# Will this change to a Trainium2 kernel pass its check?

The kernel runs 3 model parts in a row (wan, longf, mobilellm) on the 8 cores of one Trainium2 chip. It is written with Tile and Bass and kept as a source tree under src/, which a build step joins into one file. The check builds it, runs it in the instruction-level simulator with the race detector on, and compares the outputs with a reference. The source before the change passes.

## The change

~~~diff
--- a/src/common/rows.py
+++ b/src/common/rows.py
@@ -2,7 +2,9 @@
 OWN = 80
 def turn_rows(kit, s, dsts, src, banks, ready):
     pe = s.pe
-    for j, dst in enumerate(dsts):
+    for j in range(len(ready)):
+        dst, at = (dsts[j], 0) if len(dsts) > 1 else (dsts[0], 3 * j)
+        out = dst[:, at:at + 3, :]
         p = kit.bank16(banks[j])[:, 0:3 * OWN]
         pe.after(s.dve, ready[j])
         for f in range(3):
@@ -10,7 +12,7 @@
         line = s.act if j % 2 else s.dve
         line.after(pe, pe.did(last))
         view = p.rearrange("p (a b) -> p a b", a=3)
-        line.did(line.engine.activation(dst[:], view, ACT.Copy) if line is s.act else line.engine.tensor_copy(dst[:], view))
+        line.did(line.engine.activation(out, view, ACT.Copy) if line is s.act else line.engine.tensor_copy(out, view))
         s.finish(line, dst, kit.ps[banks[j] // 2])
 def wide_block(src, at, rows=128):
     return src[0:rows, at:at + 128]
--- a/src/longf/rows.py
+++ b/src/longf/rows.py
@@ -110,7 +110,7 @@
         rsqrt(s, st[:, 19:20], st[:, 18:19], "eps6", 1.0 / 1152)
         dve.after(act)
         ready = [dve.did(nc.vector.tensor_scalar(out=sb["m_y"][:, cut], in0=sb["y1"][:, cut], scalar1=st[:, 19:20], scalar2=None, op0=ALU.mult)) for cut in (slice(0, 384), slice(384, 768))]
-        turn_rows(kit, s, [sb["m_ys0"], sb["m_ys1"]], sb["m_y"], (2, 3), ready)
+        turn_rows(kit, s, [sb["m_ys"]], sb["m_y"], (2, 3), ready)
         s.finish(dve, sb["y1"], sb["l_z"], sb["l_x1"], sb["l_gm"], sb["l_bm"], sb["l_stat"], sb["m_y"], kit.ps[0])
         s.finish(act, sb["l_sq"], sb["eps5"], sb["eps6"], sb["y1"])
         s.finish(pe, sb["l_hid"], sb["ident"], sb["ones_sq"], sb["l_brow"], sb["m_y"], sb["heat"], kit.ps[2])
--- a/src/mobilellm/attention.py
+++ b/src/mobilellm/attention.py
@@ -22,10 +22,11 @@
     nc, sb = kit.nc, kit.sb
     with section(kit, "mobilellm projections") as s:
         pe, dve, act = s.pe, s.dve, s.act
-        warm(kit, s, 7, 28)
+        warm(kit, s, 7, 24)
+        copied = []
         for f in range(6):
-            dve.did(nc.vector.tensor_copy(sb["m_xt"][:, f, :, :], token_major(sb[f"m_yt{f // 3}"][:])[:, f % 3, :, :]))
-        pe.after(dve)
+            line, dst, src = (dve, act)[f % 2], sb["m_xt"][:, f, :, :], token_major(sb["m_yt"][:])[:, f, :, :]
+            copied.append((line, line.did(nc.scalar.activation(dst, src, ACT.Copy) if line is act else nc.vector.tensor_copy(dst, src))))
         x = sb["m_xt"][:].rearrange("p f r u -> p f (r u)")
         free, ends = {}, []
         turns = (("m_qa", 0, 128), ("m_k", 256, 128), ("m_qb", 128, 64))
@@ -41,6 +42,8 @@
                 pe.after(dve, free[i - 2])
             at = C.FIRST + 128 * i
             for k in range(C.KT):
+                if i == 0 and k < 6:
+                    pe.after(*copied[k])
                 last = nc.tensor.matmul(p, lhsT=x[:, k % 6, at:at + 128], rhs=sb["m_wqkv"][:, k, :], start=k == 0, stop=k == C.KT - 1)
             act.after(pe, pe.did(last))
             n = act.did(nc.scalar.activation(sb["m_v"][:, i, :], p[:, 256:320], ACT.Copy))
@@ -59,8 +62,8 @@
             else:
                 dve.did(nc.vector.tensor_scalar(out=sb[name][:], in0=src, scalar1=C.SCALE, scalar2=None, op0=ALU.mult))
             s.finish(line, sb[name], kit.ps[(4 + j) // 2])
-        s.finish(dve, sb["m_ra"], sb["m_rb"], sb["m_rot"], sb["m_cos2"], sb["m_sin2"], sb["m_yt0"], sb["m_yt1"], sb["m_xt"], kit.ps[0])
-        s.finish(act, sb["m_v"], kit.ps[0])
+        s.finish(dve, sb["m_ra"], sb["m_rb"], sb["m_rot"], sb["m_cos2"], sb["m_sin2"], sb["m_yt"], sb["m_xt"], kit.ps[0])
+        s.finish(act, sb["m_v"], kit.ps[0], sb["m_yt"], sb["m_xt"])
         s.finish(pe, sb["m_xt"], sb["m_wqkv"], sb["m_rot"], sb["ident"], sb["heat"], kit.ps[3])
 def unit(kit, n):
     sb, (i, h) = kit.sb, divmod(n, 3)
--- a/src/mobilellm/config.py
+++ b/src/mobilellm/config.py
@@ -9,15 +9,15 @@
     ("m_wqkv", [128, KT, 320], BF, "l_up", "m_qkv"), ("m_wffn", [128, KT, 768], BF, "l_out", "m_up"),
     ("m_cos", [128, 4, 32], BF, "l_o", "l_up"), ("m_sin", [128, 4, 32], BF, "l_o", "l_up"),
     ("m_cos2", [128, 4, 64], BF, "l_up", "m_qkv"), ("m_sin2", [128, 4, 64], BF, "l_up", "m_qkv"),
-    ("m_y", [OWN, 768], BF, "l_down", "l_down"), *((f"m_ys{j}", [128, 3, OWN], BF, "l_down", "m_in") for j in range(2)), *((f"m_yt{j}", [128, 8, 3, OWN], BF, "l_down", "m_qkv") for j in range(2)),
+    ("m_y", [OWN, 768], BF, "l_down", "l_down"), ("m_ys", [128, 6, OWN], BF, "l_down", "m_in"), ("m_yt", [128, 8, 6, OWN], BF, "l_down", "m_qkv"),
     ("m_xt", [128, 6, 8, OWN], BF, "m_qkv", "m_qkv"),
     ("m_ra", [128, 2, 256], BF, "m_qkv", "m_qkv"), ("m_rb", [128, 2, 256], BF, "m_qkv", "m_qkv"), ("m_rot", [128, 4, 6, 64], BF, "m_qkv", "m_qkv"),
     ("m_qa", [128, T], BF, "m_qkv", "m_attn"), ("m_qb", [64, T], BF, "m_qkv", "m_attn"), ("m_k", [128, T], BF, "m_qkv", "m_attn"),
     ("m_v", [128, 4, 64], BF, "m_qkv", "m_attn"),
     ("m_mix", [128, 2, 640], BF, "l_up", "m_o"), ("m_mix_all", [128, 16 * OWN + 48], BF, "m_attn", "m_o"),
-    ("m_x1", [OWN, D], F32, "m_o", "m_out"), ("m_sq", [OWN, D], BF, "m_o", "m_o"), ("m_h", [OWN, D], BF, "m_o", "m_o"), *((f"m_hs{j}", [128, 3, OWN], BF, "m_o", "m_up") for j in range(3)),
-    *((f"m_ht{j}", [128, 8, 3, OWN], BF, "m_o", "m_up") for j in range(3)), ("m_sg", [128, 3, T], BF, "m_up", "m_up"), ("m_hid", [128, 3, T], BF, "m_up", "m_down"),
-    *((f"m_part{j}", [128, 3, 640], BF, "m_down", "m_out") for j in range(3)), *((f"m_part_all{j}", [128, 24 * OWN + 48], BF, "m_down", "m_out") for j in range(3)),
+    ("m_x1", [OWN, D], F32, "m_o", "m_out"), ("m_sq", [OWN, D], BF, "m_o", "m_o"), ("m_h", [OWN, D], BF, "m_o", "m_o"), ("m_hs", [128, KT, OWN], BF, "m_o", "m_up"),
+    ("m_ht", [128, 8, KT, OWN], BF, "m_o", "m_up"), ("m_sg", [128, 3, T], BF, "m_up", "m_up"), ("m_hid", [128, 3, T], BF, "m_up", "m_down"),
+    *((f"m_part{j}", [128, 8, 3, OWN], BF, "m_down", "m_out") for j in range(3)), *((f"m_part_all{j}", [128, 24 * OWN + 48], BF, "m_down", "m_out") for j in range(3)),
     *((f"y2_{c}", [OWN, 384], BF, "m_out", "m_out") for c in range(3)), *((f"y2_all{c}", [OWN, 8, 384], BF, "m_out", "m_out") for c in range(3)),
 ]
 def loads(kit):
--- a/src/mobilellm/enter.py
+++ b/src/mobilellm/enter.py
@@ -16,7 +16,7 @@
         s.finish(s.dve, sb["m_cos"], sb["m_sin"], sb["m_cos2"], sb["m_sin2"], sb["m_mix"])
 def spread(kit):
     flat = lambda x, dims: x[:].rearrange(f"{dims} f u -> {dims} (f u)")
-    gather(kit, [(flat(kit.sb[f"m_yt{j}"], "p r"), flat(kit.sb[f"m_ys{j}"], "p")) for j in range(2)], "R p f -> S p R f")
+    gather(kit, [(flat(kit.sb["m_yt"], "p r"), flat(kit.sb["m_ys"], "p"))], "R p f -> S p R f")
 def fold_attention(kit):
     sb = kit.sb
     with section(kit, "mobilellm gain a") as s:
--- a/src/mobilellm/rows.py
+++ b/src/mobilellm/rows.py
@@ -36,18 +36,18 @@
         rsqrt(s, st[:, 4:5], st[:, 3:4], "eps6", 1.0 / C.D)
         dve.after(act)
         ready = [dve.did(nc.vector.tensor_scalar(out=sb["m_h"][:, cut(c)], in0=sb["m_x1"][:, cut(c)], scalar1=st[:, 4:5], scalar2=None, op0=ALU.mult)) for c in range(3)]
-        turn_rows(kit, s, [sb[f"m_hs{j}"] for j in range(3)], sb["m_h"], (3, 4, 5), ready)
+        turn_rows(kit, s, [sb["m_hs"]], sb["m_h"], (3, 4, 5), ready)
         s.finish(dve, sb["m_x1"], sb["y1"], sb["l_stat"], sb["m_h"], kit.ps[0], kit.ps[1])
         s.finish(act, sb["m_sq"], sb["m_x1"], sb["eps6"])
         s.finish(pe, sb["m_mix_all"], sb["m_h"], sb["ident"], sb["heat"], kit.ps[3])
     flat = lambda x, dims: x[:].rearrange(f"{dims} f u -> {dims} (f u)")
-    gather(kit, [(flat(sb[f"m_ht{j}"], "p r"), flat(sb[f"m_hs{j}"], "p")) for j in range(3)], "R p f -> S p R f")
+    gather(kit, [(flat(sb["m_ht"], "p r"), flat(sb["m_hs"], "p"))], "R p f -> S p R f")
 def up(kit):
     nc, sb = kit.nc, kit.sb
     with section(kit, "mobilellm up") as s:
         pe, dve, act = s.pe, s.dve, s.act
         freed = {}
-        warm(kit, s, 4, 24)
+        warm(kit, s, 4, 20)
         for m in range(3):
             banks = [kit.bank(2 * (m % 2) + a) for a in range(2)]
             if m >= 2:
@@ -55,8 +55,8 @@
             for a in range(2):
                 for lo, hi in ((0, 32), (32, 512)):
                     for k in range(C.KT):
-                        w, x = sb["m_wffn"][:, k, 384 * a + 128 * m:384 * a + 128 * m + 128], sb[f"m_ht{k // 3}"]
-                        rhs = x[:, 1, k % 3, 48:80] if hi == 32 else x[:, 2:8, k % 3, :]
+                        w, x = sb["m_wffn"][:, k, 384 * a + 128 * m:384 * a + 128 * m + 128], sb["m_ht"]
+                        rhs = x[:, 1, k, 48:80] if hi == 32 else x[:, 2:8, k, :]
                         last = nc.tensor.matmul(banks[a][:, lo:hi], lhsT=w, rhs=rhs, start=k == 0, stop=k == C.KT - 1)
                 n = pe.did(last)
                 if a == 0:
@@ -66,12 +66,12 @@
             dve.after(act)
             freed[m] = dve.did(nc.vector.tensor_tensor(out=sb["m_hid"][:, m, :], in0=banks[1], in1=sb["m_sg"][:, m, :], op=ALU.mult))
         s.finish(dve, sb["m_hid"], sb["m_sg"], kit.ps[0], kit.ps[1])
-        s.finish(pe, sb["heat"], kit.ps[2], sb["ident"], sb["m_wffn"], *(sb[f"m_ht{j}"] for j in range(3)))
+        s.finish(pe, sb["heat"], kit.ps[2], sb["ident"], sb["m_wffn"], sb["m_ht"])
 def down(kit):
     nc, sb = kit.nc, kit.sb
     with section(kit, "mobilellm down") as s:
         pe, dve, act = s.pe, s.dve, s.act
-        zeroed = {j: s.pool.did(nc.gpsimd.memset(sb[f"m_part{j}"][:, :, 0:C.FIRST], 0.0)) for j in range(3)}
+        zeroed = {j: s.pool.did(nc.gpsimd.memset(sb[f"m_part{j}"][:, 0:2, :, :], 0.0)) for j in range(3)}
         for j in range(3):
             pad(s, s.pool, sb[f"m_part_all{j}"])
         w = [s.weights(f"m_down{i}") for i in range(2)]
@@ -82,9 +82,11 @@
                 pe.after(*freed[m - 4])
             for k in range(3):
                 last = nc.tensor.matmul(p, lhsT=w[k // 2][:, k % 2, 128 * m:128 * m + 128], rhs=sb["m_hid"][:, k, :], start=k == 0, stop=k == 2)
-            line, out = (act, dve)[m % 2], sb[f"m_part{m // 3}"][:, m % 3, C.FIRST:]
+            line, out = (act, dve)[m % 2], sb[f"m_part{m // 3}"][:, :, m % 3, :]
             line.after(pe, pe.did(last))
-            freed[m] = (line, line.did(nc.scalar.activation(out, p, ACT.Copy) if line is act else nc.vector.tensor_copy(out, p)))
+            line.after(s.pool, zeroed[m // 3])
+            for dst, src in ((out[:, 1, 48:80], p[:, 0:32]), (out[:, 2:8, :], p[:, 32:512].rearrange("p (r u) -> p r u", u=OWN))):
+                freed[m] = (line, line.did(nc.scalar.activation(dst, src, ACT.Copy) if line is act else nc.vector.tensor_copy(dst, src)))
             s.finish(line, sb[f"m_part{m // 3}"], n=freed[m][1])
         for j in range(3):
             s.finish(s.pool, sb[f"m_part{j}"], n=zeroed[j])
@@ -93,8 +95,8 @@
         s.finish(act, kit.ps[2], kit.ps[3])
         s.finish(dve, kit.ps[2], kit.ps[3])
         s.finish(pe, sb["m_hid"])
-    dst = [sb[f"m_part_all{j}"][:, 0:24 * OWN].rearrange("p (r m u) -> p r m u", r=8, u=OWN) for j in range(3)]
-    scatter(kit, [(dst[j], sb[f"m_part{j}"][:]) for j in range(3)], "R p m (S u) -> S p R m u")
+    dst = [sb[f"m_part_all{j}"][:, 0:24 * OWN].rearrange("p (r f) -> p r f", r=8) for j in range(3)]
+    scatter(kit, [(dst[j], sb[f"m_part{j}"][:].rearrange("p s m u -> p s (m u)")) for j in range(3)], "R p S f -> S p R f")
 def total(kit):
     nc, sb = kit.nc, kit.sb
     with section(kit, "mobilellm total") as s:
--- a/src/schedule.py
+++ b/src/schedule.py
@@ -37,19 +37,19 @@
     nc = kit.nc
     consts.build(kit)
     begin(kit)
-    mod.first(kit)
+    norm.measure(kit)
     small_loads(kit)
-    nc.scalar.preload_act_table_set(EXP_SET)
     norm.run(kit)
     norm.rope_tables(kit)
     qkv.queries(kit)
     qkv.keys(kit)
     qkv.values(kit)
+    mod.second(kit)
     qkv.turned_keys(kit)
     qkv.turned_queries(kit)
     late_loads(kit)
+    mod.spread(kit)
     w_attention.run(kit)
-    mod.spread(kit)
     output.run(kit)
     query.run(kit)
     cross.run(kit)
--- a/src/wan/config.py
+++ b/src/wan/config.py
@@ -18,8 +18,8 @@
     ("cond_row", [1, 384], BF, "w_mod", "w_mod"), ("cond", [128, 3], BF, "w_mod", "w_attn"),
     ("vec_rows", [90, 128], BF, "w_mod", "w_mod"), ("vecs", [128, 90], F32, "w_mod", "w_up"),
     ("mod_a", [128, 12], F32, "w_mod", "w_mod"), ("mod_a_row", [12, 128], F32, "w_mod", "w_ln"), ("mod_a_rows", [12, 8, 128], F32, "w_mod", "w_ln"),
-    ("mod_b", [128, 24], F32, "w_qkv", "w_qkv"), ("mod_b_row", [24, 128], F32, "w_qkv", "w_attn"), ("mod_b_rows", [24, 8, 128], F32, "w_qkv", "w_mix"),
-    ("gate_rows", [12, 2, 128], BF, "w_mix", "w_o"),
+    ("mod_b", [128, 24], F32, "w_qkv", "w_qkv"), ("mod_b_row", [24, 128], F32, "w_qkv", "w_attn"), ("mod_b_rows", [24, 8, 128], F32, "w_qkv", "w_attn"),
+    ("gate_rows", [12, 2, 128], BF, "w_qkv", "w_attn"),
     ("mod", [128, 72], F32, "w_mod", "w_co"),
     ("mem", [128, D], BF, "w_mod", "w_qkv"), ("mem_t", [128, KT, 128], BF, "w_qkv", "w_qkv"),
     ("mk", [128, G], BF, "w_qkv", "w_qkv"), ("memkv", [128, 6, 128], BF, "w_qkv", "w_attn"),
@@ -41,7 +41,7 @@
     ("prob", [128, 3, 1024], BF, "w_attn", "m_attn"), ("prob_t", [128, 3, 1024], BF, "w_attn", "m_attn"),
     ("diag", [128, 3, 128], BF, "w_attn", "m_attn"), ("att_stat", [128, 16], F32, "w_attn", "m_attn"),
     *((f"mix{h}", [128, 8, 64], BF, "w_attn", "w_mix") for h in range(3)), *((f"mix_all{h}", [128, 8, 64], BF, "w_attn", "w_o") for h in range(3)),
-    ("x_own", [128, D], BF, "w_qkv", "w_o"), ("gate2", [128, D], BF, "w_mix", "w_o"), ("gate5", [128, D], BF, "w_mix", "w_down"),
+    ("x_own", [128, D], BF, "w_qkv", "w_o"), ("gate2", [128, D], BF, "w_attn", "w_o"), ("gate5", [128, D], BF, "w_attn", "w_down"),
     ("x1", [128, D], F32, "w_o", "w_co"), ("x1_b", [128, D], BF, "w_o", "w_o"), *((f"x1_t{c}", [128, 4, 128], BF, "w_o", "w_cq") for c in range(3)),
     ("q2", [128, D], BF, "w_cq", "w_cq"), *((f"q2_t{c}", [128, 4, 128], BF, "w_cq", "w_cross") for c in range(3)), ("cq", [128, 4], F32, "w_cq", "w_cross"),
     ("p2", [128, H, 256], BF, "w_cross", "w_cross"), ("p2_t", [128, 2 * H, 128], BF, "w_cross", "w_cross"),
--- a/src/wan/mod.py
+++ b/src/wan/mod.py
@@ -34,27 +34,29 @@
             out = psum[:, n * t:n * t + n]
             last = kit.nc.tensor.matmul(out, lhsT=rows[:, 2 * g + t, :], rhs=kit.sb["ident_f"][0:n, 0:n], start=g == 0, stop=g == 3)
     return s.pe.did(last)
-def first(kit):
-    nc, sb = kit.nc, kit.sb
-    with section(kit, "wan modulation a") as s:
-        pe, dve, act = s.pe, s.dve, s.act
-        cond, vecs = kit.bank(7)[:, 0:3], kit.bank16(6)[:, 0:90]
-        for k in range(3):
-            last = nc.tensor.matmul(cond[:, k:k + 1], lhsT=sb["cond_row"][0:1, k * 128:k * 128 + 128], rhs=sb["ones_sq"][0:1, 0:1], start=True, stop=True)
-        act.after(pe, pe.did(last))
-        act.did(nc.scalar.activation(sb["cond"][:], cond, ACT.Silu))
-        pe.did(nc.tensor.transpose(vecs, sb["vec_rows"][:, :], sb["ident"][0:90, 0:90]))
-        dve.after(pe)
-        dve.did(nc.vector.tensor_copy(sb["vecs"][:], vecs))
-        s.finish(dve, sb["vecs"])
-        pe.after(act)
-        cols, rows = kit.bank(5)[:, 0:12], kit.bank(4)[0:12, 0:128]
-        partial(kit, s, ["w_mod_a0", "w_mod_a1"], 2, 12, cols)
-        rows_out(kit, s, sb["mod_a"][:], cols, sb["mod_a_row"][:], rows)
-        s.finish(dve, sb["mod_a"], sb["mod_a_row"], kit.ps[3], kit.ps[2])
-        s.finish(pe, sb["cond_row"], sb["vec_rows"], sb["cond"], sb["ident"], sb["ident_f"], sb["ones_sq"])
-        s.finish(act, kit.ps[3])
-    gather(kit, [(sb["mod_a_rows"][:], sb["mod_a_row"][:])], "R p f -> S p R f")
+def vectors(kit, s):
+    nc, sb, (pe, dve, act) = kit.nc, kit.sb, (s.pe, s.dve, s.act)
+    cond, vecs = kit.bank(7)[:, 0:3], kit.bank16(6)[:, 0:90]
+    for k in range(3):
+        last = nc.tensor.matmul(cond[:, k:k + 1], lhsT=sb["cond_row"][0:1, k * 128:k * 128 + 128], rhs=sb["ones_sq"][0:1, 0:1], start=True, stop=True)
+    act.after(pe, pe.did(last))
+    act.did(nc.scalar.activation(sb["cond"][:], cond, ACT.Silu))
+    s.finish(act, kit.ps[3])
+    pe.did(nc.tensor.transpose(vecs, sb["vec_rows"][:, :], sb["ident"][0:90, 0:90]))
+    dve.after(pe)
+    dve.did(nc.vector.tensor_copy(sb["vecs"][:], vecs))
+    s.finish(dve, sb["vecs"], kit.ps[3])
+    pe.after(act)
+    s.finish(pe, sb["cond_row"], sb["vec_rows"], sb["ident"], sb["ones_sq"])
+def first(kit, s):
+    sb = kit.sb
+    cols, rows = kit.bank(5)[:, 0:12], kit.bank(4)[0:12, 0:128]
+    partial(kit, s, ["w_mod_a0", "w_mod_a1"], 2, 12, cols)
+    rows_out(kit, s, sb["mod_a"][:], cols, sb["mod_a_row"][:], rows)
+    s.finish(s.dve, sb["mod_a"], sb["mod_a_row"], kit.ps[2])
+    s.finish(s.pe, sb["cond"], sb["ident_f"])
+def spread_first(kit):
+    gather(kit, [(kit.sb["mod_a_rows"][:], kit.sb["mod_a_row"][:])], "R p f -> S p R f")
 def apply_first(kit, s, psum):
     nc, sb = kit.nc, kit.sb
     add_up(kit, s, sb["mod_a_rows"], psum)
--- a/src/wan/norm.py
+++ b/src/wan/norm.py
@@ -1,9 +1,8 @@
-from src.common.base import ACT, ALU
+from src.common.base import ACT, ALU, EXP_SET
 from src.common.lines import section
 from src.common.norms import moments, normalize, rsqrt, stats
 from src.common.warm import warm
-from src.wan import config as C
-from src.wan.mod import apply_first
+from src.wan import config as C, mod
 from src.wan.tokens import half
 def load(kit, s, piece, engine, pid):
     x = kit.sb[f"x_half{piece}"]
@@ -11,76 +10,79 @@
 def load_rope(kit, s, engine, pid):
     for name in ("cos", "sin"):
         s.load("load_d", kit.sb[name], half(kit.sb[name], kit.ins[f"wan_{name}"], pid % 2, 0, 4), engine)
-def run(kit):
+def tile(kit, i):
+    return kit.sb[f"x_half{i // 2}"][:, i % 2, :]
+def measure(kit):
     nc, sb = kit.nc, kit.sb
-    with section(kit, "wan first norm") as s:
-        pe, dve, act = s.pe, s.dve, s.act
+    with section(kit, "wan modulation a, norm") as s:
+        act, dve = s.act, s.dve
         st = [sb["ln_stat"][:, 21 * i:21 * i + 21] for i in range(C.TILES)]
-        normal, turned, emptied = {}, {}, {}
-        tile = lambda i: sb[f"x_half{i // 2}"][:, i % 2, :]
-        def measure(i):
+        ends = {}
+        def look(i):
             for c in range(3):
-                stats(s, tile(i), st[i], c, 3)
+                stats(s, tile(kit, i), st[i], c, 3)
             moments(s, st[i], 3)
             act.after(dve)
             rsqrt(s, st[i][:, 20:21], st[i][:, 19:20], "eps6")
-        def divide(i, n):
-            dve.after(act, n)
-            normal[i] = normalize(s, tile(i), tile(i), st[i][:, 18:19], st[i][:, 20:21])
+            ends[i] = act.n
+        def divide(i):
+            dve.after(act, ends[i])
+            normalize(s, tile(kit, i), tile(kit, i), st[i][:, 18:19], st[i][:, 20:21])
+        mod.vectors(kit, s)
+        nc.scalar.preload_act_table_set(EXP_SET)
+        warm(kit, s, 6, 8)
+        look(0)
+        look(1)
+        divide(0)
+        divide(1)
+        s.finish(dve, sb["x_half0"])
+        mod.first(kit, s)
+        look(2)
+        look(3)
+        divide(2)
+        divide(3)
+        s.finish(dve, sb["x_half1"])
+        s.finish(act, sb["ln_stat"], sb["eps6"])
+        s.finish(s.pe, sb["heat"], kit.ps[3])
+    mod.spread_first(kit)
+def run(kit):
+    nc, sb = kit.nc, kit.sb
+    with section(kit, "wan norm turned") as s:
+        pe, dve, act = s.pe, s.dve, s.act
+        turned, emptied = {}, {}
         def turn(b, k):
             j = 12 * b + k
             p = kit.bank16(j % 4)[:, 0:256]
             if j >= 4:
                 pe.after(*emptied[j - 4])
             for a in range(2):
-                i = 2 * b + a
-                last = nc.tensor.transpose(p[:, a * 128:(a + 1) * 128], tile(i)[:, k * 128:(k + 1) * 128], sb["ident"][:])
+                last = nc.tensor.transpose(p[:, a * 128:(a + 1) * 128], tile(kit, 2 * b + a)[:, k * 128:(k + 1) * 128], sb["ident"][:])
             turned[j] = pe.did(last)
         def modulate(b, k):
             j = 12 * b + k
             p, out = kit.bank16(j % 4)[:, 0:256], sb[f"h_t{b}"][:, k, :]
             scale, shift = sb["mod"][:, 12 + k:13 + k], sb["mod"][:, k:k + 1]
-            line = (act, dve)[k % 2]
+            line = act if k % 3 == 0 else dve
             line.after(pe, turned[j])
             if line is dve:
                 n = dve.did(nc.vector.tensor_scalar(out=out, in0=p, scalar1=scale, scalar2=shift, op0=ALU.mult, op1=ALU.add))
             else:
                 n = act.did(nc.scalar.activation(out, p, ACT.Identity, scale=scale, bias=shift))
             emptied[j] = (line, n)
-            if k >= C.KT - 2:
+            if k >= C.KT - 3:
                 s.finish(line, sb[f"h_t{b}"])
-        measure(0)
-        a0 = act.n
-        measure(1)
-        divide(0, a0)
-        divide(1, act.n)
         warm(kit, s, 4, 8)
-        ready = apply_first(kit, s, kit.bank(7)[:, 0:24])
+        ready = mod.apply_first(kit, s, kit.bank(7)[:, 0:24])
         act.after(dve, ready)
-        pe.after(dve, normal[1])
-        for k in range(4):
+        for k in range(3):
             turn(0, k)
-        measure(2)
-        a2 = act.n
-        for k in range(C.KT):
-            modulate(0, k)
-            if k + 4 < C.KT:
-                turn(0, k + 4)
-            if k == 5:
-                measure(3)
-                a3 = act.n
-        divide(2, a2)
-        divide(3, a3)
-        pe.after(dve, normal[3])
-        for k in range(C.KT):
-            turn(1, k)
-            if k >= 3:
-                modulate(1, k - 3)
-        for k in range(C.KT - 3, C.KT):
-            modulate(1, k)
+        for j in range(24):
+            modulate(j // 12, j % 12)
+            if j + 3 < 24:
+                turn((j + 3) // 12, (j + 3) % 12)
         s.finish(pe, sb["x_half0"], sb["x_half1"], sb["ident"], sb["ident_f"], sb["mod_a_rows"], sb["heat"], kit.ps[2])
         s.finish(dve, sb["mod"], sb["vecs"], kit.ps[0], kit.ps[1], kit.ps[3])
-        s.finish(act, sb["ln_stat"], sb["eps6"], kit.ps[1], kit.ps[0])
+        s.finish(act, kit.ps[1], kit.ps[0])
 def rope_tables(kit):
     nc, sb = kit.nc, kit.sb
     with section(kit, "wan rotary tables") as s:
--- a/src/wan/qkv.py
+++ b/src/wan/qkv.py
@@ -2,7 +2,7 @@
 from src.common.exchange import gather, swap
 from src.common.lines import section
 from src.common.norms import rsqrt
-from src.wan import config as C, memkv, mod
+from src.wan import config as C, memkv
 from src.wan.bias import bias_row
 QUERIES, KEYS = 0, 1
 def project(kit, s, name, i, psum):
@@ -118,6 +118,5 @@
         s.finish(s.act, sb["memkv"], kit.ps[3])
         s.finish(s.dve, sb["diag8"], sb["diag_m"], sb["rstd"])
         s.finish(s.pe, sb["rot"], sb["mk"], sb["ident"])
-    mod.second(kit)
     memkv.share(kit)
 
~~~

## Review

The diff moves mod.first into norm.measure, moves mod.second from src/wan/qkv.py into src/schedule.py and mod.spread within that file, and shifts tile lifetimes in src/wan/config.py. What order of phases does src/schedule.py give, and what do begin, small_loads and late_loads issue around the moved calls?

~~~text
$ cat -n src/schedule.py | sed -n '1,80p'
1	from contextlib import ExitStack
2	from src.common import consts
3	from src.common.arena import RING_SLOTS, Arena
4	from src.common.base import EXP_SET, Kit
5	from src.common.exchange import collect, on_rank0
6	from src.common.lines import section
7	from src.common.stream import Stream
8	from src.longf import attention as l_attention, config as longf, enter as l_enter, rows as l_rows
9	from src.mobilellm import attention as m_attention, config as mobilellm, enter as m_enter, rows as m_rows
10	from src.wan import attention as w_attention, bias as w_bias, config as wan, cross, cross_output, ffn, mod, norm, output, qkv, query
11	from src.wan.tokens import own, rows_of
12	FIRST, LAST = wan.STAGES[0], mobilellm.STAGES[-1]
13	GROUPS_OF_LOADS = ("load_a", "load_x0", "load_x1", "load_b", "load_c", "load_d", "load_e", "load_f", "load_g", "load_h")
14	def join_loads(first, second, third):
15	    at = [load.name for load in second].index("l_down0")
16	    return first + second[:at] + third[:1] + second[at:] + third[1:]
17	def begin(kit):
18	    sb, sync, pool = kit.sb, kit.nc.sync, kit.nc.gpsimd
19	    with section(kit, "loads") as s:
20	        mod.load(kit, s)
21	        norm.load(kit, s, 0, sync, kit.pid_sp)
22	        s.prefetch(2)
23	        norm.load(kit, s, 1, sync, kit.pid_sp)
24	        s.prefetch(4)
25	        s.load("load_b", sb["mem"], [(sb["mem"][:], kit.ins["wan_mem"][:, :])], sync)
26	        norm.load_rope(kit, s, pool, kit.pid_pool)
27	        s.prefetch(RING_SLOTS - 6)
28	def small_loads(kit):
29	    with section(kit, "small loads") as s:
30	        w_bias.load(kit, s, kit.nc.scalar)
31	        consts.load(kit, s, kit.nc.scalar, kit.pid_act)
32	def late_loads(kit):
33	    with section(kit, "late loads") as s:
34	        w_bias.load_late(kit, s, kit.nc.scalar)
35	        s.load("load_e", kit.sb["x_own"], own(kit.sb["x_own"], kit.ins["wan_x"], kit.pid_act), kit.nc.scalar)
36	def wan_layer(kit):
37	    nc = kit.nc
38	    consts.build(kit)
39	    begin(kit)
40	    mod.first(kit)
41	    small_loads(kit)
42	    nc.scalar.preload_act_table_set(EXP_SET)
43	    norm.run(kit)
44	    norm.rope_tables(kit)
45	    qkv.queries(kit)
46	    qkv.keys(kit)
47	    qkv.values(kit)
48	    qkv.turned_keys(kit)
49	    qkv.turned_queries(kit)
50	    late_loads(kit)
51	    w_attention.run(kit)
52	    mod.spread(kit)
53	    output.run(kit)
54	    query.run(kit)
55	    cross.run(kit)
56	    cross_output.run(kit)
57	    with section(kit, "longf loads") as s:
58	        l_enter.load(kit, s, nc.scalar)
59	    ffn.up(kit)
60	    ffn.send(kit, 0)
61	    ffn.keep_own(kit, 0)
62	    l_enter.vectors(kit)
63	    l_enter.hand_over(kit)
64	    ffn.send(kit, 1)
65	    ffn.keep_own(kit, 1)
66	def longf_layer(kit):
67	    nc, sb = kit.nc, kit.sb
68	    nc.scalar.preload_act_table_set(EXP_SET)
69	    l_attention.project(kit)
70	    halves = [sb["y0_lo"], sb["y0_hi"]]
71	    y0 = nc.dram_tensor("y0_whole", list(kit.outs[0].shape), wan.BF)
72	    collect(kit, [y0[:, :]], lambda r: [rows_of(y0, halves, r)])
73	    l_attention.attend(kit)
74	    with section(kit, "mobilellm loads") as s:
75	        m_enter.load(kit, s, nc.scalar)
76	    l_rows.output(kit)
77	    store_whole(kit, 0, y0, rows_of(y0, halves, 0))
78	    m_enter.tables(kit)
79	    l_rows.up(kit)
80	    m_enter.fold_attention(kit)
~~~

src/schedule.py lines 38-52 show consts.build, begin, mod.first, small_loads, norm.run, then qkv phases, and mod.spread after w_attention.run. The diff calls warm on bank 6 inside norm.measure and moves mod.second: where are warm, bank, bank16, section and the memory class defined?

~~~text
$ grep -rnE 'def (warm|bank|bank16|section|finish|did|after|second|spread|weights|prefetch|place|load|gather|scatter|run|rows_out|add_up|memory|tile|use|pad|share)\(|^class |heat|"eps6"' src/common
src/common/warm.py:1:def warm(kit, s, bank, count):
src/common/warm.py:3:        kit.nc.tensor.matmul(kit.bank(bank), lhsT=kit.sb["ident"][:], rhs=kit.sb["heat"][:], start=True, stop=True)
src/common/base.py:16:class Kit:
src/common/base.py:20:    def bank(self, b):
src/common/base.py:24:    def bank16(self, b):
src/common/arena.py:14:def place(rows, stages, base, far):
src/common/arena.py:38:class Arena:
src/common/lines.py:2:class Line:
src/common/lines.py:5:    def did(self, inst, by=1):
src/common/lines.py:9:    def after(self, line, n=None):
src/common/lines.py:11:class Section:
src/common/lines.py:17:    def finish(self, line, *tensors, n=None):
src/common/lines.py:19:    def load(self, group, tensor, parts, engine=None):
src/common/lines.py:27:    def weights(self, name, line=None):
src/common/lines.py:47:    def prefetch(self, count):
src/common/lines.py:69:def section(kit, name):
src/common/stream.py:2:class Load:
src/common/stream.py:21:class Stream:
src/common/rows.py:17:def pad(s, line, tensor):
src/common/consts.py:6:    ("eps6", [128, 1], F32), ("eps5", [128, 1], F32), ("pick", [72, 9], F32), ("heat", [128, 512], BF), ("lower", [128, 128], BF), ("upper", [128, 128], BF),
src/common/consts.py:14:def load(kit, s, engine, pid):
src/common/consts.py:20:        fills = (("heat", 0.5), ("ident", 1.0), ("ident_f", 1.0), ("lower", 0.0), ("upper", 0.0), ("ones_sq", 1.0), ("eps6", 1e-6), ("eps5", 1e-5))
src/common/consts.py:26:        for name in ("ones_sq", "heat", "eps6", "eps5"):
src/common/exchange.py:12:def gather(kit, pairs, pattern):
src/common/exchange.py:14:def scatter(kit, pairs, pattern):
src/common/attend.py:3:class Unit:
src/common/attend.py:7:class Attend:
src/common/attend.py:8:    def __init__(self, kit, s, units, wide, out_bank, heat=()):
src/common/attend.py:9:        self.kit, self.s, self.units, self.wide, self.out_bank, self.heat = kit, s, units, wide, out_bank, heat
src/common/attend.py:98:    def run(self):
src/common/attend.py:103:            if n < len(self.heat):
src/common/attend.py:104:                warm(self.kit, self.s, *self.heat[n])
src/common/attend.py:115:    def finish(self, *read):
src/common/attend.py:119:        s.finish(s.pe, kit.sb["prob"], kit.sb["ident"], kit.sb["prob_t"], kit.sb["heat"], *read)
~~~

The grep placed warm at src/common/warm.py lines 1-3, writing kit.bank(bank), and bank and bank16 at src/common/base.py lines 20 and 24. The diff has vecs in bank16(6) read by dve, then warm on bank 6: do bank(6) and bank16(6) name the same bytes?

~~~text
$ cat -n src/common/base.py | sed -n '1,60p'
1	from concourse import bass, mybir
2	BF, F32, U8 = mybir.dt.bfloat16, mybir.dt.float32, mybir.dt.uint8
3	ALU, ACT, AX = mybir.AluOpType, mybir.ActivationFunctionType, mybir.AxisListType
4	PE, DVE, SCALAR, POOL, SP = (
5	    mybir.EngineType.PE, mybir.EngineType.DVE, mybir.EngineType.Activation, mybir.EngineType.Pool, mybir.EngineType.SP,
6	)
7	CORES = 8
8	GROUPS = [list(range(CORES))]
9	EXP_SET = "natural_log_exp_and_others"
10	SIZE = {BF: 2, F32: 4, U8: 1}
11	def nbytes(shape, dtype):
12	    n = SIZE[dtype]
13	    for d in shape[1:]:
14	        n *= d
15	    return n
16	class Kit:
17	    def __init__(self, tc, ins, outs):
18	        self.tc, self.nc, self.ins, self.outs = tc, tc.nc, ins, outs
19	        self.sb, self.stream, self.turn = None, None, 0
20	    def bank(self, b):
21	        return self.ps[b // 2][:, (b % 2) * 512:(b % 2) * 512 + 512]
22	    def pair(self, p):
23	        return self.ps[p][:, :]
24	    def bank16(self, b):
25	        return self.bank(b).bitcast(BF)
26	def ds(start, size):
27	    return bass.ds(start, size)
~~~

The list also placed Line, Section and finish at src/common/lines.py lines 2-17. For the bank 6 hazard and for the copied waits in the diff: what do did, after and finish do, on which semaphore, and does a section or a matmul add any wait by itself?

~~~text
$ cat -n src/common/lines.py | sed -n '1,80p'
1	from contextlib import contextmanager
2	class Line:
3	    def __init__(self, engine, sem):
4	        self.engine, self.sem, self.n = engine, sem, 0
5	    def did(self, inst, by=1):
6	        inst.then_inc(self.sem, by)
7	        self.n += by
8	        return self.n
9	    def after(self, line, n=None):
10	        self.engine.wait_ge(line.sem, line.n if n is None else n)
11	class Section:
12	    def __init__(self, kit):
13	        nc, sem = kit.nc, kit.sems
14	        self.kit, self.done, self.loaded, self.read, self.groups = kit, {}, {}, {}, {}
15	        self.pe, self.dve, self.act = Line(nc.tensor, sem["pe"]), Line(nc.vector, sem["dve"]), Line(nc.scalar, sem["act"])
16	        self.pool, self.sp = Line(nc.gpsimd, sem["pool"]), Line(nc.sync, sem["sp"])
17	    def finish(self, line, *tensors, n=None):
18	        self.done.setdefault((line.sem, line.n if n is None else n), []).extend(t[:] for t in tensors)
19	    def load(self, group, tensor, parts, engine=None):
20	        engine = engine or self.kit.nc.sync
21	        sem = self.kit.sems[group]
22	        entry = self.groups.setdefault(group, [sem, 0, []])
23	        for dst, src in parts:
24	            engine.dma_start(out=dst, in_=src).then_inc(sem, 16)
25	            entry[1] += 16
26	        entry[2].append(tensor)
27	    def weights(self, name, line=None):
28	        stream = self.kit.stream
29	        slot = stream.slot(name)
30	        if slot in self.loaded:
31	            (line or self.pe).engine.wait_ge(stream.sems[slot], self.loaded[slot])
32	        return stream.get(name)
33	    def drop(self, name, line=None, n=None, hold=False):
34	        stream, line = self.kit.stream, line or self.pe
35	        self.read[stream.slot(name)] = (line, line.n if n is None else n)
36	        stream.release(name)
37	        if not hold:
38	            self.refill()
39	    def refill(self, line=None, n=None):
40	        stream = self.kit.stream
41	        if line:
42	            self.sp.after(line, n)
43	        while (slot := stream.free()) is not None:
44	            if slot in self.read:
45	                self.sp.after(*self.read[slot])
46	            self.loaded[slot] = stream.issue(self.loaded.get(slot, 0))
47	    def prefetch(self, count):
48	        stream = self.kit.stream
49	        for _ in range(count):
50	            slot = stream.free()
51	            self.loaded[slot] = stream.issue()
52	    def keep(self, *names):
53	        stream = self.kit.stream
54	        for name in names:
55	            self.read[stream.slot(name)] = (self.pe, self.pe.n)
56	    def close(self):
57	        stream = self.kit.stream
58	        for slot, (line, n) in self.read.items():
59	            if slot not in self.loaded:
60	                self.finish(line, stream.slots[slot], n=n)
61	        for line in (self.pe, self.dve, self.act, self.pool, self.sp):
62	            if line.n:
63	                self.done.setdefault((line.sem, line.n), [])
64	        for sem, n, tensors in self.groups.values():
65	            self.done.setdefault((sem, n), []).extend(t[:] for t in tensors)
66	        for slot, n in self.loaded.items():
67	            self.done.setdefault((stream.sems[slot], n), []).append(stream.slots[slot][:])
68	@contextmanager
69	def section(kit, name):
70	    s = Section(kit)
71	    with kit.tc.tile_critical(name=name, done=s.done):
72	        yield s
73	        s.close()
~~~

src/common/base.py lines 20-25 make bank16(6) a bitcast of bank(6); src/common/lines.py lines 5-10 add only explicit waits. The hazards are the bank 6 read against warm, mod.second and SBUF lifetimes, partial-tile finishes and the m_part layout. Does the race detector judge by semaphore order or simulated time?

~~~text
$ grep -rnE '[Rr]ace.?(detect|condition)|detect_race|happens.before|vector.?clock|[Dd]ata race' docs
(library or docs, not printed)
~~~

src/common/lines.py leaves the waits around PSUM banks inside a section to its writer. The diff rewrites mod.first and moves mod.second: which engines and waits do partial, rows_out and second in src/wan/mod.py use, and what does the first bank 6 reader wait on?

~~~text
$ cat -n src/wan/mod.py | sed -n '1,80p'
1	from src.common.base import ACT, ALU, BF
2	from src.common.exchange import gather
3	from src.common.lines import section
4	from src.wan import config as C
5	def load(kit, s):
6	    sb, ins, act = kit.sb, kit.ins, kit.nc.scalar
7	    s.load("load_a", sb["cond_row"], [(sb["cond_row"][:], ins["wan_cond"][:, :])], act)
8	    rows, blocks = sb["vec_rows"], lambda x: x.rearrange("(a b) -> a b", b=128)
9	    s.load("load_a", rows, [
10	        (rows[0:72, :], blocks(ins["wan_b_mod"][:])), (rows[72:89, :], blocks(ins["wan_b_up"][0:2176])),
11	        (rows[89:90, :], blocks(ins["wan_b_up"][2112:2240])),
12	    ], act)
13	def partial(kit, s, names, per, blocks, psum):
14	    views = [s.weights(n) for n in names]
15	    for b in range(blocks):
16	        for k in range(3):
17	            w = views[k // per][:, k % per, b * 128:b * 128 + 128]
18	            last = kit.nc.tensor.matmul(psum[:, b:b + 1], lhsT=w, rhs=kit.sb["cond"][:, k:k + 1], start=k == 0, stop=k == 2)
19	    s.pe.did(last)
20	    for n in names:
21	        s.drop(n)
22	def rows_out(kit, s, cols, psum, rows, psum_out):
23	    nc = kit.nc
24	    s.dve.after(s.pe)
25	    s.dve.did(nc.vector.tensor_copy(cols, psum))
26	    s.pe.after(s.dve)
27	    s.pe.did(nc.tensor.transpose(psum_out, cols, kit.sb["ident_f"][:]))
28	    s.dve.after(s.pe)
29	    s.dve.did(nc.vector.tensor_copy(rows, psum_out))
30	def add_up(kit, s, rows, psum):
31	    n = rows.shape[0]
32	    for t in range(2):
33	        for g in range(4):
34	            out = psum[:, n * t:n * t + n]
35	            last = kit.nc.tensor.matmul(out, lhsT=rows[:, 2 * g + t, :], rhs=kit.sb["ident_f"][0:n, 0:n], start=g == 0, stop=g == 3)
36	    return s.pe.did(last)
37	def first(kit):
38	    nc, sb = kit.nc, kit.sb
39	    with section(kit, "wan modulation a") as s:
40	        pe, dve, act = s.pe, s.dve, s.act
41	        cond, vecs = kit.bank(7)[:, 0:3], kit.bank16(6)[:, 0:90]
42	        for k in range(3):
43	            last = nc.tensor.matmul(cond[:, k:k + 1], lhsT=sb["cond_row"][0:1, k * 128:k * 128 + 128], rhs=sb["ones_sq"][0:1, 0:1], start=True, stop=True)
44	        act.after(pe, pe.did(last))
45	        act.did(nc.scalar.activation(sb["cond"][:], cond, ACT.Silu))
46	        pe.did(nc.tensor.transpose(vecs, sb["vec_rows"][:, :], sb["ident"][0:90, 0:90]))
47	        dve.after(pe)
48	        dve.did(nc.vector.tensor_copy(sb["vecs"][:], vecs))
49	        s.finish(dve, sb["vecs"])
50	        pe.after(act)
51	        cols, rows = kit.bank(5)[:, 0:12], kit.bank(4)[0:12, 0:128]
52	        partial(kit, s, ["w_mod_a0", "w_mod_a1"], 2, 12, cols)
53	        rows_out(kit, s, sb["mod_a"][:], cols, sb["mod_a_row"][:], rows)
54	        s.finish(dve, sb["mod_a"], sb["mod_a_row"], kit.ps[3], kit.ps[2])
55	        s.finish(pe, sb["cond_row"], sb["vec_rows"], sb["cond"], sb["ident"], sb["ident_f"], sb["ones_sq"])
56	        s.finish(act, kit.ps[3])
57	    gather(kit, [(sb["mod_a_rows"][:], sb["mod_a_row"][:])], "R p f -> S p R f")
58	def apply_first(kit, s, psum):
59	    nc, sb = kit.nc, kit.sb
60	    add_up(kit, s, sb["mod_a_rows"], psum)
61	    s.dve.after(s.pe)
62	    s.dve.did(nc.vector.tensor_tensor(out=sb["mod"][:, 0:24], in0=psum, in1=sb["vecs"][:, 0:24], op=ALU.add))
63	    s.dve.after(s.dve)
64	    return s.dve.did(nc.vector.tensor_scalar(out=sb["mod"][:, 12:24], in0=sb["mod"][:, 12:24], scalar1=1.0, scalar2=None, op0=ALU.add))
65	def second(kit):
66	    nc, sb = kit.nc, kit.sb
67	    with section(kit, "wan modulation b") as s:
68	        cols, rows = kit.bank(7)[:, 0:24], kit.bank(6)[0:24, 0:128]
69	        partial(kit, s, ["w_mod_b0", "w_mod_b1", "w_mod_b2"], 1, 24, cols)
70	        rows_out(kit, s, sb["mod_b"][:], cols, sb["mod_b_row"][:], rows)
71	        s.finish(s.dve, sb["mod_b"], sb["mod_b_row"], kit.ps[3])
72	        s.finish(s.pe, sb["cond"], sb["ident_f"])
73	    gather(kit, [(sb["mod_b_rows"][:], sb["mod_b_row"][:])], "R p f -> S p R f")
74	def spread(kit):
75	    nc, sb = kit.nc, kit.sb
76	    with section(kit, "wan modulation spread") as s:
77	        pe, dve = s.pe, s.dve
78	        psum = kit.bank(7)[:, 0:48]
79	        add_up(kit, s, sb["mod_b_rows"], psum)
80	        dve.after(pe)
~~~

src/wan/mod.py did not make PE wait on the vecs copy before bank 5 either; line 26 has PE wait on dve before the transpose into bank 4. The docs grep pointed to docs/trainium-docs/memories/02-psum.md lines 189 and 206, on unordered bank accesses. Does that page judge a matmul and a DVE read by order or by overlap in time?

~~~text
$ cat -n docs/trainium-docs/memories/02-psum.md | sed -n '178,215p'
(library or docs, not printed)
~~~

docs/trainium-docs/memories/02-psum.md line 206 says that the simulator's race detector reports accesses of two engines to the same bank and quadrant when nothing orders them, whichever bytes they touch. The diff's longer lifetimes in src/wan/config.py could still stop the build earlier: how does src/common/arena.py place tiles and what does it reject?

~~~text
$ cat -n src/common/arena.py | sed -n '1,80p'
1	from src.common.base import BF, F32, U8, nbytes
2	ARENA_BYTES = 206 * 1024
3	RING_SLOTS, SLOT_BYTES = 18, 6144
4	PAD = 64
5	FAR = 5
6	def round_up(n):
7	    return (n + PAD - 1) // PAD * PAD
8	def plan(rows, stages, base):
9	    for far in range(FAR, 0, -1):
10	        out = place(rows, stages, base, far)
11	        if not isinstance(out, str):
12	            return out
13	    raise AssertionError(out)
14	def place(rows, stages, base, far):
15	    at = {s: i for i, s in enumerate(stages)}
16	    size_of = lambda r: round_up(nbytes(r[1], r[2]))
17	    life = lambda r: at[r[4]] - at[r[3]] + 1
18	    todo = sorted(rows, key=lambda r: (life(r) < len(stages), -life(r) * size_of(r), r[0]))
19	    placed, out = [], {}
20	    for name, shape, dtype, first, last in todo:
21	        lo, hi, size = at[first], at[last], round_up(nbytes(shape, dtype))
22	        assert lo <= hi and name not in out, name
23	        best = None
24	        for offset in sorted({0, *(o + s for o, s, _, _ in placed), *(o - size for o, _, _, _ in placed)}):
25	            if offset < 0 or offset + size > base:
26	                continue
27	            gap = far
28	            for o, s, a, b in placed:
29	                if o < offset + size and offset < o + s:
30	                    gap = min(gap, a - hi if a > hi else lo - b)
31	            if gap > 0 and (best is None or gap > best[0]):
32	                best = (gap, offset)
33	        if not best:
34	            return f"{name}: no {size} bytes at {first}..{last}"
35	        placed.append((best[1], size, lo, hi))
36	        out[name] = (best[1], shape, dtype)
37	    return out
38	class Arena:
39	    def __init__(self, ctx, nc, rows, stages):
40	        region = ctx.enter_context(nc.sbuf_tensor("arena", [128, ARENA_BYTES], U8))
41	        base = nc.lookup_mloc(region).addr
42	        self.ring = [
43	            nc.alloc_sbuf_tensor_at(f"ring{i}", [128, SLOT_BYTES // 2], BF, offset=base + i * SLOT_BYTES)
44	            for i in range(RING_SLOTS)
45	        ]
46	        above = base + RING_SLOTS * SLOT_BYTES
47	        self.of = {
48	            name: nc.alloc_sbuf_tensor_at(name, list(shape), dtype, offset=above + offset)
49	            for name, (offset, shape, dtype) in plan(rows, stages, ARENA_BYTES - RING_SLOTS * SLOT_BYTES).items()
50	        }
51	        self.ps = [ctx.enter_context(nc.psum_tensor(f"ps{i}", [128, 1024], F32)) for i in range(4)]
52	    def __getitem__(self, name):
53	        return self.of[name]
~~~

src/common/arena.py lines 22-35 place rows in 206*1024-18*6144 = 100352 bytes and reject a row without a gap. The diff adds gate2, gate5 and gate_rows to w_attn. Which rows of src/wan/config.py live in w_qkv and w_attn, and in what stage and stream order?

~~~text
$ cat -n src/wan/config.py | sed -n '1,75p'
1	from src.common.base import BF, F32, ds
2	from src.common.stream import Load, block
3	T, D, H, MEM = 1024, 1536, 12, 256
4	KT, HEADS, G, TILES = 12, 3, 384, 4
5	SCALE = 0.088388348
6	HID = 2240
7	HT = 18
8	UP_BLOCKS = [(c, min(512, HID - c)) for c in range(0, HID, 512)]
9	HALF = D // 2
10	GROUPED = ("core_a", "core_b")
11	SPEC = {
12	    "wan_w_mod": (GROUPED, None), "wan_cond": (None, GROUPED), "wan_mem": ("hbm", None), "wan_w_up": (None, "hbm"), "wan_b_up": ("hbm",), "wan_w_down": ("hbm", None),
13	    **{f"wan_w_{n}": (None, GROUPED) for n in ("q", "k", "v", "ck", "cv")},
14	    **{f"wan_{n}": (GROUPED,) for n in ("b_q", "b_k", "b_v", "b_ck", "b_cv", "g_qn", "g_kn", "g_ckn")},
15	}
16	STAGES = ["w_mod", "w_ln", "w_qkv", "w_attn", "w_mix", "w_o", "w_cq", "w_cross", "w_co", "w_up", "w_down", "w_out"]
17	BUFFERS = [
18	    ("cond_row", [1, 384], BF, "w_mod", "w_mod"), ("cond", [128, 3], BF, "w_mod", "w_attn"),
19	    ("vec_rows", [90, 128], BF, "w_mod", "w_mod"), ("vecs", [128, 90], F32, "w_mod", "w_up"),
20	    ("mod_a", [128, 12], F32, "w_mod", "w_mod"), ("mod_a_row", [12, 128], F32, "w_mod", "w_ln"), ("mod_a_rows", [12, 8, 128], F32, "w_mod", "w_ln"),
21	    ("mod_b", [128, 24], F32, "w_qkv", "w_qkv"), ("mod_b_row", [24, 128], F32, "w_qkv", "w_attn"), ("mod_b_rows", [24, 8, 128], F32, "w_qkv", "w_mix"),
22	    ("gate_rows", [12, 2, 128], BF, "w_mix", "w_o"),
23	    ("mod", [128, 72], F32, "w_mod", "w_co"),
24	    ("mem", [128, D], BF, "w_mod", "w_qkv"), ("mem_t", [128, KT, 128], BF, "w_qkv", "w_qkv"),
25	    ("mk", [128, G], BF, "w_qkv", "w_qkv"), ("memkv", [128, 6, 128], BF, "w_qkv", "w_attn"),
26	    ("memkv_all", [128, 8, 6, 128], BF, "w_qkv", "w_cross"),
27	    ("brow", [128, D], BF, "w_qkv", "w_down"), ("brow_g", [128, 768], BF, "w_mod", "w_qkv"),
28	    ("g_q", [128, G], BF, "w_mod", "w_qkv"), ("g_k", [128, G], BF, "w_mod", "w_qkv"), ("g_ck", [128, G], BF, "w_mod", "w_qkv"),
29	    ("g_cq", [128, D], BF, "w_qkv", "w_cq"),
30	    *((f"x_half{j}", [128, 2, D], BF, "w_mod", "w_ln") for j in range(2)), ("ln_stat", [128, 84], F32, "w_ln", "w_ln"), *((f"h_t{b}", [128, KT, 256], BF, "w_ln", "w_qkv") for b in range(2)),
31	    ("cos", [128, TILES, 64], BF, "w_mod", "w_ln"), ("sin", [128, TILES, 64], BF, "w_mod", "w_ln"),
32	    ("cos2", [128, TILES, 64, 2], BF, "w_ln", "w_qkv"), ("sin2", [128, TILES, 64, 2], BF, "w_ln", "w_qkv"),
33	    ("raw", [128, 2, G], BF, "w_qkv", "w_qkv"), ("rope_a", [128, 2, G], BF, "w_qkv", "w_qkv"), ("rope_b", [128, 2, G], BF, "w_qkv", "w_qkv"),
34	    ("rot", [128, 2, TILES, G], BF, "w_qkv", "w_qkv"), ("square", [128, 512], BF, "w_qkv", "w_cq"),
35	    ("ssq", [128, 9], F32, "w_qkv", "w_qkv"), ("sum_row", [9, 128], F32, "w_qkv", "w_qkv"), ("sum_rows", [72, 128], F32, "w_qkv", "w_qkv"),
36	    ("rstd", [128, 9], F32, "w_qkv", "w_qkv"), ("stat", [128, 64], F32, "w_cross", "w_co"),
37	    ("diag8", [128, 8, 128], BF, "w_qkv", "w_qkv"), ("diag4", [128, 4, 128], BF, "w_cross", "w_cross"), ("diag_m", [128, 128], BF, "w_qkv", "w_qkv"),
38	    ("k_own", [128, HEADS, 512], BF, "w_qkv", "w_attn"), ("k_oth", [128, HEADS, 512], BF, "w_qkv", "w_attn"),
39	    ("v_own", [128, TILES, G], BF, "w_qkv", "w_attn"), ("v_oth", [128, TILES, G], BF, "w_qkv", "w_attn"),
40	    ("q_t", [128, HEADS, 512], BF, "w_qkv", "w_attn"),
41	    ("prob", [128, 3, 1024], BF, "w_attn", "m_attn"), ("prob_t", [128, 3, 1024], BF, "w_attn", "m_attn"),
42	    ("diag", [128, 3, 128], BF, "w_attn", "m_attn"), ("att_stat", [128, 16], F32, "w_attn", "m_attn"),
43	    *((f"mix{h}", [128, 8, 64], BF, "w_attn", "w_mix") for h in range(3)), *((f"mix_all{h}", [128, 8, 64], BF, "w_attn", "w_o") for h in range(3)),
44	    ("x_own", [128, D], BF, "w_qkv", "w_o"), ("gate2", [128, D], BF, "w_mix", "w_o"), ("gate5", [128, D], BF, "w_mix", "w_down"),
45	    ("x1", [128, D], F32, "w_o", "w_co"), ("x1_b", [128, D], BF, "w_o", "w_o"), *((f"x1_t{c}", [128, 4, 128], BF, "w_o", "w_cq") for c in range(3)),
46	    ("q2", [128, D], BF, "w_cq", "w_cq"), *((f"q2_t{c}", [128, 4, 128], BF, "w_cq", "w_cross") for c in range(3)), ("cq", [128, 4], F32, "w_cq", "w_cross"),
47	    ("p2", [128, H, 256], BF, "w_cross", "w_cross"), ("p2_t", [128, 2 * H, 128], BF, "w_cross", "w_cross"),
48	    *((f"cmix{c}", [128, 4, 128], BF, "w_cross", "w_co") for c in range(3)), ("x2", [128, D], F32, "w_co", "w_down"),
49	    ("x2_h", [128, D], BF, "w_co", "w_co"), *((f"h2{o}{c}", [128, 4, 128], BF, "w_co", "w_up") for c in range(3) for o in ("", "_oth")),
50	    ("hid", [128, HT, 256], BF, "w_up", "w_down"), ("x2g", [128, HALF], F32, "w_down", "w_down"),
51	    *((f"part{i}{o}", [128, HALF], BF, "w_down", "w_down") for i in range(2) for o in ("", "_oth")),
52	    *((f"y0_{h}", [128, HALF], BF, "w_down", "l_o") for h in ("lo", "hi")),
53	]
54	def loads(kit):
55	    ins, out = kit.ins, []
56	    rows = lambda src, k, n: src[k * 128:(k + n) * 128].rearrange("(k p) c -> p k c", p=128)
57	    def grouped(name):
58	        w = ins[f"wan_w_{name}"]
59	        return [block(f"w_{name}{i}", rows(w, 6 * i, 6), (6, G)) for i in range(2)]
60	    w_a, w_b = (ins["wan_w_mod"][:, ds(kit.pid_sp % 2 * n + at, n)] for at, n in ((0, D), (3072, 2 * D)))
61	    first = [block(f"w_mod_a{k // 2}", rows(w_a, k, n), (n, D)) for k, n in ((0, 2), (2, 1))]
62	    rest = [block(f"w_mod_b{k}", rows(w_b, k, 1), (1, 2 * D)) for k in range(3)]
63	    out += first + grouped("q") + grouped("k") + grouped("ck") + grouped("v") + grouped("cv") + rest
64	    w_o = ins["wan_w_o"][:, :].rearrange("(g h p) c -> p g h c", h=3, p=128)
65	    out += [block(f"w_o{i}", w_o[:, i % 2 * 2:i % 2 * 2 + 2, i // 2, :], (2, D)) for i in range(6)]
66	    for name in ("cq", "co"):
67	        out += [block(f"w_{name}{i}", rows(ins[f"wan_w_{name}"], 2 * i, 2), (2, D)) for i in range(6)]
68	    for b, (c, n) in enumerate(UP_BLOCKS):
69	        out += [block(f"w_up{b}_{i}", rows(ins["wan_w_up"], 6 * i, 6)[:, :, c:c + n], (6, n)) for i in range(2)]
70	    w = ins["wan_w_down"]
71	    for half in range(2):
72	        cols = slice(half * HALF, (half + 1) * HALF)
73	        out += [block(f"w_down{half}_{i}", rows(w, 4 * i, 4)[:, :, cols], (4, HALF)) for i in range(4)]
74	        last = lambda view, cols=cols: [(view[:, 0, :], w[2048:2176, cols]), (view[64:128, 1, :], w[2176:2240, cols])]
75	        out.append(Load(f"w_down{half}_4", (2, HALF), last))
~~~

src/wan/config.py lines 62-65 put w_mod_b after w_cv and before w_o; rows in w_attn with the new gate rows sum well below 100352 by declared sizes, though fragmentation stays open. Does src/wan/qkv.py use or release a weight after values, such that an earlier mod.second breaks ring order?

~~~text
$ cat -n src/wan/qkv.py | sed -n '62,123p'
62	        s.dve.after(s.pe)
63	        s.dve.did(nc.vector.tensor_copy(sb["sum_row"][:], p))
64	        s.finish(s.dve, sb["sum_row"], kit.ps[0])
65	        s.finish(s.pe, sb["ssq"], sb["ident_f"], sb["ident"])
66	    gather(kit, [(sb["sum_rows"][:], sb["sum_row"][:])], "R p f -> S (R p) f")
67	def values(kit):
68	    nc, sb = kit.nc, kit.sb
69	    with section(kit, "wan values") as s:
70	        free = {}
71	        for i in range(C.TILES):
72	            p = kit.bank(4 + i % 2)[:, 0:C.G]
73	            if i >= 2:
74	                s.pe.after(s.act, free[i - 2])
75	            s.act.after(s.pe, project(kit, s, "v", i, p))
76	            free[i] = s.act.did(nc.scalar.activation(sb["v_own"][:, i, :], p, ACT.Copy))
77	        s.finish(s.act, sb["v_own"], kit.ps[2])
78	        memkv.values(kit, s, kit.bank(6)[:, 0:C.G])
79	        s.finish(s.act, sb["memkv"], kit.ps[3])
80	        s.finish(s.pe, sb["h_t0"], sb["h_t1"], sb["ones_sq"], sb["brow_g"], sb["mem_t"])
81	def diagonal(kit, s, out, column):
82	    return s.dve.did(kit.nc.vector.tensor_scalar(out=out, in0=kit.sb["ident"][:], scalar1=column, scalar2=None, op0=ALU.mult))
83	def feature_major(kit, s, which, name, first_bank, ready):
84	    nc, sb, (pe, dve, act) = kit.nc, kit.sb, (s.pe, s.dve, s.act)
85	    for h in range(C.HEADS):
86	        p = kit.bank(first_bank + h)
87	        for i in range(C.TILES):
88	            if h == 0:
89	                pe.after(dve, ready[i])
90	            last = nc.tensor.matmul(p[:, i * 128:(i + 1) * 128], lhsT=sb["rot"][:, which, i, h * 128:(h + 1) * 128], rhs=sb["diag8"][:, 4 * which + i, :], start=True, stop=True)
91	        line = dve if h == 1 else act
92	        line.after(pe, pe.did(last))
93	        line.did(nc.scalar.activation(sb[name][:, h, :], p, ACT.Copy) if line is act else nc.vector.tensor_copy(sb[name][:, h, :], p))
94	        s.finish(line, sb[name], kit.ps[(first_bank + h) // 2])
95	def turned_keys(kit):
96	    nc, sb = kit.nc, kit.sb
97	    with section(kit, "wan keys turned") as s:
98	        psum = kit.bank(7)[:, 0:9]
99	        s.pe.did(nc.tensor.matmul(psum, lhsT=sb["sum_rows"][:], rhs=sb["pick"][:], start=True, stop=True))
100	        s.act.after(s.pe)
101	        rsqrt(s, sb["rstd"][:], psum, "eps6", 1.0 / C.D)
102	        s.dve.after(s.act)
103	        ready = [diagonal(kit, s, sb["diag8"][:, 4 + i, :], sb["rstd"][:, 4 + i:5 + i]) for i in range(C.TILES)]
104	        feature_major(kit, s, KEYS, "k_own", 0, ready)
105	        s.dve.did(nc.vector.tensor_scalar(out=sb["rstd"][:, 0:4], in0=sb["rstd"][:, 0:4], scalar1=C.SCALE, scalar2=None, op0=ALU.mult))
106	        s.finish(s.dve, sb["diag8"], sb["rstd"])
107	        s.finish(s.act, sb["eps6"], kit.ps[3])
108	        s.finish(s.pe, sb["rot"], sb["sum_rows"], sb["pick"], sb["ident"])
109	    swap(kit, [(sb["k_oth"][:], sb["k_own"][:]), (sb["v_oth"][:], sb["v_own"][:])])
110	def turned_queries(kit):
111	    nc, sb = kit.nc, kit.sb
112	    with section(kit, "wan queries turned") as s:
113	        ready = [diagonal(kit, s, sb["diag8"][:, i, :], sb["rstd"][:, i:i + 1]) for i in range(C.TILES)]
114	        diagonal(kit, s, sb["diag_m"][:], sb["rstd"][:, 8:9])
115	        feature_major(kit, s, QUERIES, "q_t", 3, ready)
116	        s.pe.after(s.dve)
117	        memkv.turn(kit, s, kit.bank(6)[:, 0:C.G], sb["diag_m"][:])
118	        s.finish(s.act, sb["memkv"], kit.ps[3])
119	        s.finish(s.dve, sb["diag8"], sb["diag_m"], sb["rstd"])
120	        s.finish(s.pe, sb["rot"], sb["mk"], sb["ident"])
121	    mod.second(kit)
122	    memkv.share(kit)
~~~

src/wan/qkv.py lines 95-120 showed no weight call in the turned phases directly; memkv.turn was not opened. The diff runs measure before small_loads, and measure reads eps6, heat and ident. Does src/common/consts.py, listed earlier at lines 6-26, fill these in build or in load?

~~~text
$ cat -n src/common/consts.py | sed -n '1,50p'
1	import numpy as np
2	from src.common.base import ALU, BF, F32, ds
3	from src.common.lines import section
4	ROWS = [
5	    ("ident", [128, 128], BF), ("ident_f", [128, 128], F32), ("ones_sq", [128, 128], BF),
6	    ("eps6", [128, 1], F32), ("eps5", [128, 1], F32), ("pick", [72, 9], F32), ("heat", [128, 512], BF), ("lower", [128, 128], BF), ("upper", [128, 128], BF),
7	]
8	NEG = -1e30
9	def pick_table():
10	    out = np.zeros((2, 8, 9, 9), np.float32)
11	    for t in range(2):
12	        out[t, t::2] = np.eye(9)
13	    return out.reshape(2, 72, 9)
14	def load(kit, s, engine, pid):
15	    table = kit.nc.inline_tensor(pick_table())
16	    s.load("load_c", kit.sb["pick"], [(kit.sb["pick"][:], table[ds(pid % 2, 1), :, :].rearrange("a r c -> (a r) c"))], engine)
17	def build(kit):
18	    nc, sb = kit.nc, kit.sb
19	    with section(kit, "constants") as s:
20	        fills = (("heat", 0.5), ("ident", 1.0), ("ident_f", 1.0), ("lower", 0.0), ("upper", 0.0), ("ones_sq", 1.0), ("eps6", 1e-6), ("eps5", 1e-5))
21	        filled = {name: s.dve.did(nc.vector.memset(sb[name][:], value)) for name, value in fills}
22	        for name, op, sign, fill in (("ident", ALU.is_equal, 1, 0.0), ("ident_f", ALU.is_equal, 1, 0.0), ("lower", ALU.is_ge, 1, NEG), ("upper", ALU.is_ge, -1, NEG)):
23	            s.pool.after(s.dve, filled[name])
24	            done = s.pool.did(nc.gpsimd.affine_select(out=sb[name][:], in_=sb[name][:], pattern=[[-sign, 128]], compare_op=op, fill=fill, base=0, channel_multiplier=sign))
25	            s.finish(s.pool, sb[name], n=done)
26	        for name in ("ones_sq", "heat", "eps6", "eps5"):
27	            s.finish(s.dve, sb[name], n=filled[name])
~~~

The diff's attention hunk replaces one PE wait on dve by copied[k] waits only in the value loop at i equal to 0. In src/mobilellm/attention.py, does the value loop come before every other reader of m_xt?

~~~text
$ cat -n src/mobilellm/attention.py | sed -n '18,66p'
18	    rot, twice = sb["m_rot"][:, i, :, :], lambda v: v[:, 3:4, :].to_broadcast([128, 2, 64])
19	    dve.did(nc.vector.tensor_tensor(out=rot[:, 0:3, :], in0=a[:, 0:3, :], in1=b[:, 0:3, :], op=ALU.add))
20	    return dve.did(nc.vector.tensor_tensor(out=rot[:, 4:6, :], in0=twice(a), in1=twice(b), op=ALU.add))
21	def project(kit):
22	    nc, sb = kit.nc, kit.sb
23	    with section(kit, "mobilellm projections") as s:
24	        pe, dve, act = s.pe, s.dve, s.act
25	        warm(kit, s, 7, 28)
26	        for f in range(6):
27	            dve.did(nc.vector.tensor_copy(sb["m_xt"][:, f, :, :], token_major(sb[f"m_yt{f // 3}"][:])[:, f % 3, :, :]))
28	        pe.after(dve)
29	        x = sb["m_xt"][:].rearrange("p f r u -> p f (r u)")
30	        free, ends = {}, []
31	        turns = (("m_qa", 0, 128), ("m_k", 256, 128), ("m_qb", 128, 64))
32	        def turn(i):
33	            pe.after(dve, ends[i])
34	            flat = sb["m_rot"][:, i, :, :].rearrange("p h e -> p (h e)")
35	            for j, (name, lo, n) in enumerate(turns):
36	                last = nc.tensor.transpose(kit.bank16(4 + j)[0:n, 128 * i:128 * i + 128], flat[:, lo:lo + n], sb["ident"][:])
37	            return last
38	        for i in range(4):
39	            p = kit.bank(i % 2)[:, 0:320]
40	            if i >= 2:
41	                pe.after(dve, free[i - 2])
42	            at = C.FIRST + 128 * i
43	            for k in range(C.KT):
44	                last = nc.tensor.matmul(p, lhsT=x[:, k % 6, at:at + 128], rhs=sb["m_wqkv"][:, k, :], start=k == 0, stop=k == C.KT - 1)
45	            act.after(pe, pe.did(last))
46	            n = act.did(nc.scalar.activation(sb["m_v"][:, i, :], p[:, 256:320], ACT.Copy))
47	            dve.after(act, n)
48	            ends.append(rotate(kit, s, i, p, free))
49	            if i >= 2:
50	                turn(i - 2)
51	        turn(2)
52	        n = pe.did(turn(3))
53	        for j, (name, lo, width) in enumerate(turns):
54	            line = act if j == 1 else dve
55	            line.after(pe, n)
56	            src = kit.bank16(4 + j)[0:width, 0:512]
57	            if j == 1:
58	                act.did(nc.scalar.activation(sb[name][:], src, ACT.Copy))
59	            else:
60	                dve.did(nc.vector.tensor_scalar(out=sb[name][:], in0=src, scalar1=C.SCALE, scalar2=None, op0=ALU.mult))
61	            s.finish(line, sb[name], kit.ps[(4 + j) // 2])
62	        s.finish(dve, sb["m_ra"], sb["m_rb"], sb["m_rot"], sb["m_cos2"], sb["m_sin2"], sb["m_yt0"], sb["m_yt1"], sb["m_xt"], kit.ps[0])
63	        s.finish(act, sb["m_v"], kit.ps[0])
64	        s.finish(pe, sb["m_xt"], sb["m_wqkv"], sb["m_rot"], sb["ident"], sb["heat"], kit.ps[3])
65	def unit(kit, n):
66	    sb, (i, h) = kit.sb, divmod(n, 3)
~~~

src/common/consts.py lines 20-27 fill eps6, heat and ident in build, so the earlier measure keeps its inputs; attention.py lines 38-44 put the first m_xt reader in the value loop, where the diff waits per slice. The bank 6 hazard remains: does the check report it as a race?

## Verdict

1. The change splits mod.first into mod.vectors and mod.first inside norm.measure, and inserts warm(kit, s, 6, 8) after vectors. 2. vectors has PE transpose vec_rows into bank16(6); dve waits for PE and copies vecs out. base.py lines 20-25 make bank16(6) a bitcast of bank(6), and warm.py lines 1-3 have PE write the whole bank with no wait. 3. Before, mod.py lines 50-56 followed pe.after(act) with banks 5 and 4, then ended the section with finish entries. Now bank 6 is rewritten inside the section. lines.py lines 5-10 add only explicit waits. PE's wait is on act, whose Silu waits on the cond matmuls and never on dve, so nothing orders the vecs read before warm. The PSUM page says that such unordered accesses to one bank and quadrant are reported: this fires. 4. Attention: consts and slices are ordered; lines 38-44 start with the value loop and each copied[k] is awaited by k below 6. 5. mod.second: config.py lines 62-65 have w_mod_b after w_cv and before w_o, consistent with its new place; memkv.turn was not opened. 6. Memory: arena.py lines 22-35 allow 100352 bytes; the w_attn rows fit by declared size, but fragmentation and the joined m_hs, m_ht, m_ys and m_yt were not placed: open, likely fine. 7. The m_part exchange layout and the gate spread were not read through: open. The bank 6 race weighs most.

Forecast: data race.

## The check

~~~text
tile_stack_wan_longf_mobilellm.py: 34 modules, 1990 lines
E   concourse.bass_interp.WorkerRaceCondition: Worker process crashed during simulation: 1 (exit code 1), 2 (exit code 1), 3 (exit code 1), 4 (exit code 1), 5 (exit code 1), 6 (exit code 1), 7 (exit code 1), 8 (exit code 1)
E   Worker 1 raised bass_rust.PsumBankConflict: PSUM bank conflict (core 0): DVE READ(ps3) and the earlier PE WRITE(ps3) both use PSUM bank 6, partitions 0-31, and nothing orders them: the earlier instruction is PE instruction #5 and engine DVE is only synchronized with PE instructions through #4. Two engines may not access one 2048-byte PSUM bank within the same 32-partition quadrant at the same time, reads included and whether or not their bytes overlap (here partitions 0-127 on PE and 0-127 on DVE): the bank is one single-ported RAM per partition and the hardware does not arbitrate. On trn2 the NEFF runs to completion and NRT reports TRAINIUM_NC_ERROR_TYPE_PSUM_COLLISION (NRT_EXEC_COMPLETED_WITH_ERR, code 1004), a colliding read can return corrupted data and a colliding Activation or DVE write is mostly dropped; measured for every pairing of a PE write, an Activation read or write and a DVE read or write in one block, clean across quadrants and across banks. Order the two with a semaphore wait, or put them on different banks. (neuron-cc's scheduler fences such pairs, in a pass con
E   Prior Instruction I-401 :  PE Matmult wait:S[act]>=1 out=[dt.float32@ps3_set:[[1024, 128], [1, 512]]] in=[dt.bfloat16@timed_kernel/heat_112_set:[[512, 128], [1, 512]], dt.bfloat16@timed_kernel/ident_114_set:[[128, 128], [1, 128]]] start_tensor_calc=True stop_tensor_calc=True tile_size=(128, 128) tile_position=(0, 0)  layer=timed_kernel
E   Current Instruction I-398 : DVE TensorCopy wait:S[dve]>=8 out=[dt.float32@timed_kernel/vecs_182_set:[[90, 128], [1, 90]]] in=[dt.bfloat16@ps3_set:[[2048, 128], [1, 90]]]  update:S[dve]++1 layer=timed_kernel
E   Prior WRITE AP: PhysicalAccessPattern(ap=[[1024, 128], [1, 512]], offset=0, dtype=dt.float32, dynamic_ap_info=None, memref='ps3', memsetref='ps3_set', shape_register=None, bass_ap=None)
E   Current READ AP: PhysicalAccessPattern(ap=[[2048, 128], [1, 90]], offset=0, dtype=dt.bfloat16, dynamic_ap_info=None, memref='ps3', memsetref='ps3_set', shape_register=None, bass_ap=None)
E   Prior Instruction Traceback:
E     File "test_sim_stack_wan_longf_mobilellm.py", line 1161, in test_tile_stack_wan_longf_mobilellm
E       _rtest()
E     File "test_sim_stack_wan_longf_mobilellm.py", line 867, in test_tile_stack_wan_longf_mobilellm
E       _ret = tile_stack_wan_longf_mobilellm_kernel(tc, ins, outs)
E     File "src/main.py:7, in tile_stack_wan_longf_mobilellm_kernel
E       schedule__run(tc, ins, outs)
E     File "src/schedule.py:114, in schedule__run
E       schedule__wan_layer(kit)
E     File "src/schedule.py:40, in schedule__wan_layer
E       wan_norm__measure(kit)
E     File "src/wan/norm.py:33, in wan_norm__measure
E       common_warm__warm(kit, s, 6, 8)
E     File "src/common/warm.py:3, in common_warm__warm
E       kit.nc.tensor.matmul(kit.bank(bank), lhsT=kit.sb["ident"][:], rhs=kit.sb["heat"][:], start=True, stop=True)
E   Current Instruction Traceback:
E     File "test_sim_stack_wan_longf_mobilellm.py", line 1161, in test_tile_stack_wan_longf_mobilellm
E       _rtest()
E     File "test_sim_stack_wan_longf_mobilellm.py", line 867, in test_tile_stack_wan_longf_mobilellm
E       _ret = tile_stack_wan_longf_mobilellm_kernel(tc, ins, outs)
E     File "src/main.py:7, in tile_stack_wan_longf_mobilellm_kernel
E       schedule__run(tc, ins, outs)
E     File "src/schedule.py:114, in schedule__run
E       schedule__wan_layer(kit)
E     File "src/schedule.py:40, in schedule__wan_layer
E       wan_norm__measure(kit)
E     File "src/wan/norm.py:31, in wan_norm__measure
E       wan_mod__vectors(kit, s)
E     File "src/wan/mod.py:47, in wan_mod__vectors
E       dve.did(nc.vector.tensor_copy(sb["vecs"][:], vecs))
E   (The other workers' errors are in this exception's `raised`, and on stderr.)
1 failed
~~~

## Finding the cause

The check reported the bank 6 pair as PsumBankConflict: the warm matmul waits for act at 1 while the vecs copy reads that bank. Bank 7 is read in vectors by the Silu that PE already awaits. Does warming bank 7 clear the conflict and let the run finish?

The message names bank 6 of ps3: the DVE read is the vecs copy at src/wan/mod.py line 47, the PE write is the warm matmul at src/wan/norm.py line 33. In vectors, PE transposes vec_rows into bank16(6), which base.py line 25 makes the same bytes as bank(6), and dve waits for it before copying. PE then waits on act at 1, the Silu that reads bank 7, and not on dve. The change's line warm(kit, s, 6, 8) makes PE rewrite bank 6 at once, without a wait on the copy. Bank 7 holds cond, read by the Silu that PE has already awaited, so warming bank 7 is ordered; finish already gives PE's count for ps[3], and mod.first counts PE instructions after the warm matmuls.

~~~diff
--- a/src/wan/norm.py
+++ b/src/wan/norm.py
@@ -30,7 +30,7 @@
             normalize(s, tile(kit, i), tile(kit, i), st[i][:, 18:19], st[i][:, 20:21])
         mod.vectors(kit, s)
         nc.scalar.preload_act_table_set(EXP_SET)
-        warm(kit, s, 6, 8)
+        warm(kit, s, 7, 8)
         look(0)
         look(1)
         divide(0)
~~~

The bank 6 conflict should be gone, and the warm matmuls on bank 7 are ordered after the Silu by the existing wait on act. The run likely passes, although memkv.turn, the gate spread and the m_part exchange were not read through.

~~~text
tile_stack_wan_longf_mobilellm.py: 34 modules, 1990 lines
E   concourse.bass_interp.WorkerRaceCondition: Worker process crashed during simulation: 1 (exit code 1), 2 (exit code 1), 3 (exit code 1), 4 (exit code 1), 5 (exit code 1), 6 (exit code 1), 7 (exit code 1), 8 (exit code 1)
E   Worker 1 raised bass_rust.RaceCondition: Single-core race (core 0)
E   READ(timed_kernel/mod_198) without proper synchronization with prior op WRITE(timed_kernel/mod_198) which is DVE instruction #33, but this READ is only synchronized with DVE instructions through #32.
E   Prior Instruction I-552 : DVE TensorScalarPtr wait:S[dve]>=32 out=[dt.float32@timed_kernel/mod_198_set+12:[[72, 128], [1, 12]]] in=[dt.float32@timed_kernel/mod_198_set+12:[[72, 128], [1, 12]], 1] op0=AluOpType.add reverse0=False op1=AluOpType.bypass reverse1=False apply_transpose=False is_tensor_scalar_addr=False is_scalar_tensor_tensor=False is_tensor_tensor_scan=False negate_second_output=False  update:S[dve]++1 layer=timed_kernel
E   Current Instruction I-565 : DVE TensorScalarPtr wait:S[pe]>=7 out=[dt.bfloat16@timed_kernel/h_t0_141_set+256:[[3072, 128], [1, 256]]] in=[dt.bfloat16@ps0_set+1024:[[2048, 128], [1, 256]], dt.float32@timed_kernel/mod_198_set+13:[[72, 128], [1, 1]], dt.float32@timed_kernel/mod_198_set+1:[[72, 128], [1, 1]]] op0=AluOpType.mult reverse0=False op1=AluOpType.add reverse1=False apply_transpose=False is_tensor_scalar_addr=False is_scalar_tensor_tensor=False is_tensor_tensor_scan=False negate_second_output=False  update:S[dve]++1 layer=timed_kernel
E   Prior WRITE AP: PhysicalAccessPattern(ap=[[72, 128], [1, 12]], offset=12, dtype=dt.float32, dynamic_ap_info=None, memref='timed_kernel/mod_198', memsetref='timed_kernel/mod_198_set', shape_register=None, bass_ap=None)
E   Current READ AP: PhysicalAccessPattern(ap=[[72, 128], [1, 1]], offset=13, dtype=dt.float32, dynamic_ap_info=None, memref='timed_kernel/mod_198', memsetref='timed_kernel/mod_198_set', shape_register=None, bass_ap=None)
E   Shadow view of prior WRITE:214
E   Shadow view of current READ:226
E   Prior Instruction Traceback:
E     File "test_sim_stack_wan_longf_mobilellm.py", line 1161, in test_tile_stack_wan_longf_mobilellm
E       _rtest()
E     File "test_sim_stack_wan_longf_mobilellm.py", line 867, in test_tile_stack_wan_longf_mobilellm
E       _ret = tile_stack_wan_longf_mobilellm_kernel(tc, ins, outs)
E     File "src/main.py:7, in tile_stack_wan_longf_mobilellm_kernel
E       schedule__run(tc, ins, outs)
E     File "src/schedule.py:114, in schedule__run
E       schedule__wan_layer(kit)
E     File "src/schedule.py:42, in schedule__wan_layer
E       wan_norm__run(kit)
E     File "src/wan/norm.py:75, in wan_norm__run
E       ready = wan_mod__apply_first(kit, s, kit.bank(7)[:, 0:24])
E     File "src/wan/mod.py:66, in wan_mod__apply_first
E       return s.dve.did(nc.vector.tensor_scalar(out=sb["mod"][:, 12:24], in0=sb["mod"][:, 12:24], scalar1=1.0, scalar2=None, op0=common_base__ALU.add))
E   Current Instruction Traceback:
E     File "test_sim_stack_wan_longf_mobilellm.py", line 1161, in test_tile_stack_wan_longf_mobilellm
E       _rtest()
E     File "test_sim_stack_wan_longf_mobilellm.py", line 867, in test_tile_stack_wan_longf_mobilellm
E       _ret = tile_stack_wan_longf_mobilellm_kernel(tc, ins, outs)
E     File "src/main.py:7, in tile_stack_wan_longf_mobilellm_kernel
E       schedule__run(tc, ins, outs)
E     File "src/schedule.py:114, in schedule__run
E       schedule__wan_layer(kit)
E     File "src/schedule.py:42, in schedule__wan_layer
E       wan_norm__run(kit)
E     File "src/wan/norm.py:80, in wan_norm__run
E       modulate(j // 12, j % 12)
E     File "src/wan/norm.py:68, in modulate
E       n = dve.did(nc.vector.tensor_scalar(out=out, in0=p, scalar1=scale, scalar2=shift, op0=common_base__ALU.mult, op1=common_base__ALU.add))
E   caused by RuntimeError: in instruction I-565: OpDebugInfo(OpDebugInfoData { op_name: None, tensorizer_id: None, filename: Some("tile_stack_wan_longf_mobilellm.py"), lineno: Some(1610), bass_funcname: Some("wan_norm__run.<locals>.modulate"), kernel_name: Some("test_tile_stack_wan_longf_mobilellm:timed_kernel"), 
E   (The other workers' errors are in this exception's `raised`, and on stderr.)
1 failed
~~~

The bank 6 conflict no longer appears; the message names the DVE read of mod in modulate at src/wan/norm.py line 68, unordered after the add at src/wan/mod.py line 66. Which waits does run issue on dve between apply_first and the first dve modulate?

~~~text
$ cat -n src/wan/norm.py | sed -n '13,92p'
13	def tile(kit, i):
14	    return kit.sb[f"x_half{i // 2}"][:, i % 2, :]
15	def measure(kit):
16	    nc, sb = kit.nc, kit.sb
17	    with section(kit, "wan modulation a, norm") as s:
18	        act, dve = s.act, s.dve
19	        st = [sb["ln_stat"][:, 21 * i:21 * i + 21] for i in range(C.TILES)]
20	        ends = {}
21	        def look(i):
22	            for c in range(3):
23	                stats(s, tile(kit, i), st[i], c, 3)
24	            moments(s, st[i], 3)
25	            act.after(dve)
26	            rsqrt(s, st[i][:, 20:21], st[i][:, 19:20], "eps6")
27	            ends[i] = act.n
28	        def divide(i):
29	            dve.after(act, ends[i])
30	            normalize(s, tile(kit, i), tile(kit, i), st[i][:, 18:19], st[i][:, 20:21])
31	        mod.vectors(kit, s)
32	        nc.scalar.preload_act_table_set(EXP_SET)
33	        warm(kit, s, 7, 8)
34	        look(0)
35	        look(1)
36	        divide(0)
37	        divide(1)
38	        s.finish(dve, sb["x_half0"])
39	        mod.first(kit, s)
40	        look(2)
41	        look(3)
42	        divide(2)
43	        divide(3)
44	        s.finish(dve, sb["x_half1"])
45	        s.finish(act, sb["ln_stat"], sb["eps6"])
46	        s.finish(s.pe, sb["heat"], kit.ps[3])
47	    mod.spread_first(kit)
48	def run(kit):
49	    nc, sb = kit.nc, kit.sb
50	    with section(kit, "wan norm turned") as s:
51	        pe, dve, act = s.pe, s.dve, s.act
52	        turned, emptied = {}, {}
53	        def turn(b, k):
54	            j = 12 * b + k
55	            p = kit.bank16(j % 4)[:, 0:256]
56	            if j >= 4:
57	                pe.after(*emptied[j - 4])
58	            for a in range(2):
59	                last = nc.tensor.transpose(p[:, a * 128:(a + 1) * 128], tile(kit, 2 * b + a)[:, k * 128:(k + 1) * 128], sb["ident"][:])
60	            turned[j] = pe.did(last)
61	        def modulate(b, k):
62	            j = 12 * b + k
63	            p, out = kit.bank16(j % 4)[:, 0:256], sb[f"h_t{b}"][:, k, :]
64	            scale, shift = sb["mod"][:, 12 + k:13 + k], sb["mod"][:, k:k + 1]
65	            line = act if k % 3 == 0 else dve
66	            line.after(pe, turned[j])
67	            if line is dve:
68	                n = dve.did(nc.vector.tensor_scalar(out=out, in0=p, scalar1=scale, scalar2=shift, op0=ALU.mult, op1=ALU.add))
69	            else:
70	                n = act.did(nc.scalar.activation(out, p, ACT.Identity, scale=scale, bias=shift))
71	            emptied[j] = (line, n)
72	            if k >= C.KT - 3:
73	                s.finish(line, sb[f"h_t{b}"])
74	        warm(kit, s, 4, 8)
75	        ready = mod.apply_first(kit, s, kit.bank(7)[:, 0:24])
76	        act.after(dve, ready)
77	        for k in range(3):
78	            turn(0, k)
79	        for j in range(24):
80	            modulate(j // 12, j % 12)
81	            if j + 3 < 24:
82	                turn((j + 3) // 12, (j + 3) % 12)
83	        s.finish(pe, sb["x_half0"], sb["x_half1"], sb["ident"], sb["ident_f"], sb["mod_a_rows"], sb["heat"], kit.ps[2])
84	        s.finish(dve, sb["mod"], sb["vecs"], kit.ps[0], kit.ps[1], kit.ps[3])
85	        s.finish(act, kit.ps[1], kit.ps[0])
86	def rope_tables(kit):
87	    nc, sb = kit.nc, kit.sb
88	    with section(kit, "wan rotary tables") as s:
89	        for a in range(2):
90	            s.dve.did(nc.vector.tensor_copy(sb["cos2"][:, :, :, a], sb["cos"][:]))
91	            s.dve.did(nc.vector.tensor_scalar(out=sb["sin2"][:, :, :, a], in0=sb["sin"][:], scalar1=-1.0 if a == 0 else 1.0, scalar2=None, op0=ALU.mult))
92	        s.finish(s.dve, sb["cos"], sb["sin"], sb["cos2"], sb["sin2"])
~~~

src/wan/norm.py lines 74-81 give dve a wait on pe from apply_first to its first modulate, and none on its own add. Line 76 gives act a wait on ready. Does a dve wait on that same count remove the race on mod?

The message names a read of mod by DVE in modulate, src/wan/norm.py line 68, against the DVE write of mod columns 12 to 23 in apply_first, src/wan/mod.py line 66. That write is DVE instruction 33 and the read is synchronized through 32. apply_first returns the write's count as ready, and norm.py line 76 makes act wait on it. The dve modulate at k equal to 1 waits on pe at line 66 for its transposes, which follow x_half and not mod. The change took measure and divide out of run: measure(2) stood between apply_first and the first dve modulate, while divide(0) and divide(1) stood before apply_first and divide(2) and divide(3) after the loop over modulate(0, k). With those lines gone, dve reads mod without a wait for its own last write.

~~~diff
--- a/src/wan/norm.py
+++ b/src/wan/norm.py
@@ -74,6 +74,7 @@
         warm(kit, s, 4, 8)
         ready = mod.apply_first(kit, s, kit.bank(7)[:, 0:24])
         act.after(dve, ready)
+        dve.after(dve, ready)
         for k in range(3):
             turn(0, k)
         for j in range(24):
~~~

The race on mod should be gone, because each dve modulate follows a wait on the count of the add. The phases after norm.run are then likely reached; the run likely passes, with mod.second, the gate spread and the m_part exchange still unproven.

~~~text
tile_stack_wan_longf_mobilellm.py: 34 modules, 1991 lines
Relative error of output 0 in the simulator: 2.558e-03
Relative error of output 1 in the simulator: 4.765e-03
Relative error of output 2 in the simulator: 6.048e-03
1 passed
~~~

The fix was run again with one part left out at a time (lines of the changed kernel):
- src/wan/norm.py:33: needed; without it: E   concourse.bass_interp.WorkerRaceCondition: Worker process crashed during simulation: 1 (exit code 1), 2 (exit code 1), 3 (exit code 1), 4 (exit code 1), 5 (exit code 1), 6 (exit code 1), 7 (exit c
- src/wan/norm.py:77: needed; without it: E   concourse.bass_interp.WorkerRaceCondition: Worker process crashed during simulation: 1 (exit code 1), 2 (exit code 1), 3 (exit code 1), 4 (exit code 1), 5 (exit code 1), 6 (exit code 1), 7 (exit c

## Why

The change left two orders open. In src/wan/norm.py, warm made PE write bank 6 after a wait for act at 1, which did not cover DVE's vecs copy from that bank; the first run raised PsumBankConflict. With warm on bank 7, whose Silu PE had awaited, the next run raised RaceCondition: DVE's modulate read mod, synchronized through DVE instruction 32, while apply_first's add was 33. With dve.after(dve, ready) added, the run passed; leaving out either repair failed. The runs do not isolate what ordered mod before the change.

The first try slipped in expecting a pass from bank 7 alone: act awaited ready, but DVE did not before its modulate.

In these runs the bank 6 pair and the mod pair failed while no wait ordered them; warming bank 7 behind the Silu wait and making DVE await ready held.

Read before the verdict: src/schedule.py:1-80, src/common/base.py:1-60, src/common/lines.py:1-80, src/wan/mod.py:1-80, docs/trainium-docs/memories/02-psum.md:178-215, src/common/arena.py:1-80, src/wan/config.py:1-75, src/wan/qkv.py:62-123, src/common/consts.py:1-50, src/mobilellm/attention.py:18-66.
